# Will this change to a Trainium2 kernel pass its check?

The kernel runs 3 model parts in a row (whispe, codegen350, persimmon) on the 8 cores of one Trainium2 chip. It is written with Tile and Bass and kept as a source tree under src/, which a build step joins into one file. The check builds it, runs it in the instruction-level simulator with the race detector on, and compares the outputs with a reference. The source before the change passes.

## The change

~~~diff
--- a/src/common/sems.py
+++ b/src/common/sems.py
@@ -11,7 +11,7 @@
     rq sw t2 r1 rr vt vtt ve
     sq fa fu bc br be bs bu
     f3 y3
-    sent sent_p0 sent_p1 got0 got1 got20 got21 got22 got23 fin
+    sent sent_p0 sent_p1 got0 got0b got1 got20 got21 got22 got23 fin
 """.split()
 REMOTE = """
     hello
--- a/src/main.py
+++ b/src/main.py
@@ -17,7 +17,8 @@
     nc = tc.nc
     with ExitStack() as stack:
         K = Kit(tc, ins, outs, Arena(nc, stack), Sems(tc))
-        K.y0 = nc.dram_tensor("y0_rows", [768, 1024], BF, addr_space="Shared")
+        K.y0 = nc.dram_tensor("y0_rows", [512, 1024], BF, addr_space="Shared")
+        K.y0b = nc.dram_tensor("y0_last", [256, 1024], BF, addr_space="Shared")
         K.y1 = nc.dram_tensor("y1_rows", [512, 1024], BF, addr_space="Shared")
         K.y2 = [nc.dram_tensor(f"y2_cols{n}", [256, 512], BF, addr_space="Shared") for n in range(4)]
         layers(K)
--- a/src/schedule.py
+++ b/src/schedule.py
@@ -74,7 +74,7 @@
         qkv.keep(K, b, x)
 def whispe_rounds(K):
     A = first.HEADS
-    ahead = {(0, 0): (1, 1), (0, 3): (2, 0), (1, 0): (2, 1)}
+    ahead = {(0, 1): (1, 1), (0, 4): (2, 0), (1, 1): (2, 1)}
     for b in range(3):
         for k in range(6):
             attention.piece(K, A, b, b, k)
@@ -83,11 +83,11 @@
             if (b, k) in ahead:
                 r, T = ahead[b, k]
                 attention.score_half(K, A, r, r, T)
-            if (b, k) in ((0, 4), (1, 2)):
+            if (b, k) in ((0, 5), (1, 3)):
                 if b == 0:
                     K.pe.wait_ge(K.sem.colv, 1)
                 attention.maxima_row(K, A, b + 1, b + 1, bank=7)
-            if (b, k) == (1, 4):
+            if (b, k) == (1, 5):
                 tables.turn(K)
             if (b, k) == (2, 2):
                 oproj.turn(K, 0)
@@ -138,9 +138,9 @@
             quadnorm.combine(K, 3)
             norm2.finish(K, 0)
             fuse.chunk(K, 3)
+    quadnorm.turn(K, 3, 0)
     fuse.chunk(K, 4)
     ffn1.down_first(K, 2)
-    quadnorm.turn(K, 3, 0)
     out1.add(K, 1)
     norm2.read(K, 1)
     pieces1(K, 2)
@@ -154,9 +154,9 @@
         ffn1.deal(K, b, n)
 def codegen(K):
     A = second.HEADS
+    quadnorm.turn(K, 4, 1)
     qkv2.project(K, 0)
     qkv2.take(K, 0)
-    quadnorm.turn(K, 4, 1)
     qkv2.rotate(K, 0)
     qkv2.turn_values(K, 0)
     ffn2.up(K, 0, 0)
@@ -171,21 +171,21 @@
     heads2(K, 1)
     out1.send(K, 0)
     out1.send(K, 1)
-    for pair in range(2):
-        ffn2.up(K, 1, pair)
-        ffn2.gelu(K, 1, pair)
-    K.act.preload_act_table_set("exp_and_others")
+    ffn2.up(K, 1, 0)
+    ffn2.gelu(K, 1, 0)
     qkv2.wait_heads(K)
     attention.score_half(K, A, 3, 1, 0)
+    ffn2.up(K, 1, 1)
+    ffn2.gelu(K, 1, 1)
+    K.act.preload_act_table_set("exp_and_others")
+    attention.score_half(K, A, 3, 1, 1)
     ffn2.up(K, 0, 1, tiles=(0,))
-    attention.score_half(K, A, 3, 1, 1)
+    attention.maxima_row(K, A, 3, 1)
     ffn2.up(K, 0, 1, tiles=(1,))
-    attention.maxima_row(K, A, 3, 1)
-    out1.add(K, 2)
     attention.piece(K, A, 3, 1, 0)
     attention.piece(K, A, 3, 1, 1)
     K.pe.wait_ge(K.sem.ge, 18)
-    K.pe.wait_ge(K.sem.yq, 3)
+    K.pe.wait_ge(K.sem.hs, 5)
     attention.score_half(K, A, 4, 0, 0, banks=(0, 6))
     attention.piece(K, A, 3, 1, 2)
     attention.values(K, A, 3, 1, 0)
@@ -195,12 +195,14 @@
     attention.values(K, A, 3, 1, 2)
     attention.values(K, A, 3, 1, 3)
     ffn2.mixed(K, 1)
+    out1.add(K, 2)
     attention.maxima_row(K, A, 4, 0, bank=0)
     ffn2.down_first(K, 1)
     attention.piece(K, A, 4, 0, 0)
     attention.piece(K, A, 4, 0, 1)
     ffn2.turn_mix(K, 1)
     pieces2(K, 1)
+    K.pool.wait_ge(K.sem.r_p[3][1], exchange.HERE)
     out1.send(K, 2)
     attention.values(K, A, 4, 0, 0)
     attention.values(K, A, 4, 0, 1)
@@ -241,8 +243,7 @@
         if m == 2:
             out2.add(K, 0)
             out2.send(K, 0)
-    K.sp.wait_ge(K.sem.r_h[5], exchange.HERE)
-    landed_rows(K, K.sp, (0, 1, 2), K.sem.got0)
+    landed_rows(K, K.pool, (2,), K.sem.got0b)
     landed_rows(K, K.pool, (3, 4), K.sem.got1)
     for n in range(4):
         for T in range(2):
@@ -273,10 +274,11 @@
     stream.stream(K, first.load("wo0"), loads1.loads(K))
     stream.stream(K, second.load("wq"), loads2.loads(K))
     stream.stream(K, third.load("wu0"), loads3.loads(K))
+    landed_rows(K, K.sp, (0, 1), K.sem.got0)
 def layers(K):
     S, m = K.sem, K.mem
     prelude(K)
-    done = {(S.got0, 1): [K.y0[:, :]], (S.got1, 1): [K.y1[:, :]], **{(S.got2[n], 1): [K.y2[n][:, :]] for n in range(4)}, (S.fin, 2): [*(t[:] for t in m.placed), m.psum[:]]}
+    done = {(S.got0, 1): [K.y0[:, :]], (S.got0b, 1): [K.y0b[:, :]], (S.got1, 1): [K.y1[:, :]], **{(S.got2[n], 1): [K.y2[n][:, :]] for n in range(4)}, (S.fin, 2): [*(t[:] for t in m.placed), m.psum[:]]}
     with K.tc.tile_critical(name="layers", done=done):
         weights(K)
         whispe_heads(K)
@@ -285,7 +287,8 @@
         codegen(K)
         persimmon(K)
         finish(K)
-    K.sp.dma_start(out=K.outs[0][:, :], in_=K.y0[:, :])
+    K.sp.dma_start(out=K.outs[0][0:512, :], in_=K.y0[:, :])
+    K.sp.dma_start(out=K.outs[0][512:768, :], in_=K.y0b[:, :])
     K.sp.dma_start(out=K.outs[1][:, :], in_=K.y1[:, :])
     for n in range(4):
         K.sp.dma_start(out=K.outs[2][:, 512 * n : 512 * n + 512], in_=K.y2[n][:, :])
--- a/src/whispe/out.py
+++ b/src/whispe/out.py
@@ -5,5 +5,5 @@
     K.dve.wait_ge(K.sem.zc, b + 1)
     fold.output_rows(K, b, K.mem.z[:, b, :])
 def send(K, b):
-    fold.send_rows(K, b, K.y0[block(b), :])
+    fold.send_rows(K, b, K.y0[block(b), :] if b < 2 else K.y0b[:, :])
 
~~~

## Review

The diff reorders calls in src/schedule.py, splits y0 into y0 and y0b, and moves the landed_rows waits between the sp and pool queues. What order of calls does src/schedule.py have around the hunks of codegen?

~~~text
$ cat -n src/schedule.py | sed -n '150,229p'
150	    for n, T in ffn1.PIECES:
151	        ffn1.down(K, b, n, T)
152	def deal1(K, b):
153	    for n in range(2):
154	        ffn1.deal(K, b, n)
155	def codegen(K):
156	    A = second.HEADS
157	    qkv2.project(K, 0)
158	    qkv2.take(K, 0)
159	    quadnorm.turn(K, 4, 1)
160	    qkv2.rotate(K, 0)
161	    qkv2.turn_values(K, 0)
162	    ffn2.up(K, 0, 0)
163	    ffn2.gelu(K, 0, 0)
164	    for c in (5, 6, 7):
165	        fuse.chunk(K, c)
166	    K.pool.wait_ge(*quadnorm.arrived(K, 4))
167	    deal1(K, 2)
168	    K.pe.wait_ge(K.sem.rq, 2)
169	    K.pe.wait_ge(K.sem.ve, 1)
170	    consts.warm(K, 16, 2)
171	    heads2(K, 1)
172	    out1.send(K, 0)
173	    out1.send(K, 1)
174	    for pair in range(2):
175	        ffn2.up(K, 1, pair)
176	        ffn2.gelu(K, 1, pair)
177	    K.act.preload_act_table_set("exp_and_others")
178	    qkv2.wait_heads(K)
179	    attention.score_half(K, A, 3, 1, 0)
180	    ffn2.up(K, 0, 1, tiles=(0,))
181	    attention.score_half(K, A, 3, 1, 1)
182	    ffn2.up(K, 0, 1, tiles=(1,))
183	    attention.maxima_row(K, A, 3, 1)
184	    out1.add(K, 2)
185	    attention.piece(K, A, 3, 1, 0)
186	    attention.piece(K, A, 3, 1, 1)
187	    K.pe.wait_ge(K.sem.ge, 18)
188	    K.pe.wait_ge(K.sem.yq, 3)
189	    attention.score_half(K, A, 4, 0, 0, banks=(0, 6))
190	    attention.piece(K, A, 3, 1, 2)
191	    attention.values(K, A, 3, 1, 0)
192	    attention.piece(K, A, 3, 1, 3)
193	    attention.values(K, A, 3, 1, 1)
194	    attention.score_half(K, A, 4, 0, 1, banks=(0, 6))
195	    attention.values(K, A, 3, 1, 2)
196	    attention.values(K, A, 3, 1, 3)
197	    ffn2.mixed(K, 1)
198	    attention.maxima_row(K, A, 4, 0, bank=0)
199	    ffn2.down_first(K, 1)
200	    attention.piece(K, A, 4, 0, 0)
201	    attention.piece(K, A, 4, 0, 1)
202	    ffn2.turn_mix(K, 1)
203	    pieces2(K, 1)
204	    out1.send(K, 2)
205	    attention.values(K, A, 4, 0, 0)
206	    attention.values(K, A, 4, 0, 1)
207	    ffn2.mixed(K, 0)
208	    ffn2.gelu(K, 0, 1)
209	    ffn2.down_first(K, 0)
210	    ffn2.turn_mix(K, 0)
211	    out2.add(K, 1)
212	    norm3.read(K)
213	    for T in range(2):
214	        ffn2.down(K, 0, 0, T)
215	    quadnorm.combine(K, 5)
216	    norm3.finish(K)
217	    ffn2.down(K, 0, 1, 0)
218	    quadnorm.turn(K, 5, 2)
219	    ffn2.down(K, 0, 1, 1)
220	    for n in range(2):
221	        ffn2.deal(K, 0, n)
222	    out2.send(K, 1)
223	def heads2(K, b):
224	    qkv2.project(K, b)
225	    qkv2.take(K, b)
226	    qkv2.rotate(K, b)
227	    qkv2.turn_values(K, b)
228	def pieces2(K, b):
229	    for n in range(2):
~~~

Lines 171-204 of src/schedule.py show score_half of head set 3 placed after both ffn2.up calls, and line 188 waiting on yq 3 before score_half 4 takes banks 0 and 6. Which lines increment and wait on yq, hs, ge and r_p?

~~~text
$ grep -rnE 'sem\.(yq|hs|ge|r_p|got0|sq|r_h)\b|S\.(yq|hs|ge|r_p|r_h)\b' src
src/schedule.py:187:    K.pe.wait_ge(K.sem.ge, 18)
src/schedule.py:188:    K.pe.wait_ge(K.sem.yq, 3)
src/schedule.py:244:    K.sp.wait_ge(K.sem.r_h[5], exchange.HERE)
src/schedule.py:245:    landed_rows(K, K.sp, (0, 1, 2), K.sem.got0)
src/common/fold.py:6:        K.pe.wait_ge(S.yq, f)
src/common/fold.py:7:        K.pe.wait_ge(S.hs, f + 3 if f < 3 else f + 2)
src/common/fold.py:11:        K.pe.wait_ge(S.r_p[f][n], HERE)
src/common/fold.py:19:    K.dve.tensor_tensor(out=m.y[:, f, :], in0=m.bank(6)[:, 0:256], in1=residual, op=ALU.add).then_inc(S.yq, 1)
src/common/fold.py:21:    K.pool.wait_ge(K.sem.yq, f + 1)
src/common/quadnorm.py:45:    K.act.copy(out=m.hT[:, q, :], in_=out).then_inc(S.hs, 1)
src/common/quadnorm.py:46:    K.pool.wait_ge(S.hs, q + 1)
src/common/quadnorm.py:47:    gather(K, m.every[:, slot], m.hT[:, q, :], S.r_h[q])
src/common/quadnorm.py:53:    return K.sem.r_h[q], HERE
src/common/ffn.py:8:        K.pe.wait_ge(S.ge, t - 2)
src/common/ffn.py:14:    K.act.activation(out=halves_first(hid), in_=slot_of(K, t), func=ACT.Gelu_apprx_tanh, bias=bias).then_inc(K.sem.ge, 1)
src/whispe/ffn.py:22:    K.pe.wait_ge(S.ge, 4 * b + 2)
src/whispe/ffn.py:30:        K.pe.wait_ge(S.ge, 4 * b + 4)
src/whispe/ffn.py:38:    ffn.deal(K, b, n, mem.pe[:, b, :, half], mem.part[:, b % 2, :, half], S.r_p[b][n], (S.sent_p0, S.sent_p1)[b % 2])
src/whispe/oproj.py:20:        K.pe.wait_ge(S.hs, 1)
src/persimmon/fuse.py:27:    K.pe.wait_ge(S.ge, 20)
src/persimmon/norm.py:4:    K.dve.wait_ge(K.sem.yq, ROWS + 1)
src/persimmon/ffn.py:21:    K.act.activation(out=r, in_=ffn.slot_of(K, t), func=ACT.Relu, bias=mem.bup3[:, m : m + 1]).then_inc(S.ge, 1)
src/persimmon/ffn.py:22:    K.dve.wait_ge(S.ge, t + 1)
src/persimmon/ffn.py:29:        K.pe.wait_ge(K.sem.sq, 4)
src/persimmon/out.py:10:        K.pe.wait_ge(S.yq, 5)
src/persimmon/out.py:11:        K.pe.wait_ge(S.hs, 6)
src/codegen350/norm.py:3:    K.dve.wait_ge(K.sem.yq, b + 1)
src/codegen350/ffn.py:38:        K.pe.wait_ge(K.sem.ge, GELUS[b][pair])
src/codegen350/ffn.py:53:    ffn.deal(K, i, n, mem.pe[:, b, :, half], mem.part[:, b, :, half], S.r_p[i][n], (S.sent_p0, S.sent_p1)[b])
~~~

The grep showed yq raised at src/common/fold.py:19 and read at fold.py:6 and 21, hs raised at src/common/quadnorm.py:45, ge raised at src/common/ffn.py:14, and no r_p wait but fold.py:11. What does fold.py order on bank 6 and on the partial sums, and which waits stand before out1.add's matmuls?

~~~text
$ cat -n src/common/fold.py | sed -n '1,45p'
1	from src.common.exchange import HERE, place_rows
2	from src.common.kit import ALU, quarter, rows_of
3	def fold(K, f, slot, at):
4	    S, m, out = K.sem, K.mem, K.mem.bank(6)[:, 0:256]
5	    if f:
6	        K.pe.wait_ge(S.yq, f)
7	        K.pe.wait_ge(S.hs, f + 3 if f < 3 else f + 2)
8	    for j in range(4):
9	        K.pe.matmul(out[rows_of(j)], lhsT=m.ones[at : at + 1, 0:32], rhs=m.bd12[at : at + 1, quarter(j)], start=True, stop=False)
10	    for n in range(2):
11	        K.pe.wait_ge(S.r_p[f][n], HERE)
12	        for T in range(2):
13	            for j in (2 * n, 2 * n + 1):
14	                t = K.pe.matmul(out[rows_of(j)], lhsT=m.sel[:, T, :], rhs=m.pe[:, slot, T, quarter(j)], start=False, stop=T == 1)
15	    t.then_inc(S.fo, 1)
16	def output_rows(K, f, residual):
17	    S, m = K.sem, K.mem
18	    K.dve.wait_ge(S.fo, f + 1)
19	    K.dve.tensor_tensor(out=m.y[:, f, :], in0=m.bank(6)[:, 0:256], in1=residual, op=ALU.add).then_inc(S.yq, 1)
20	def send_rows(K, f, dst):
21	    K.pool.wait_ge(K.sem.yq, f + 1)
22	    place_rows(K, dst, K.mem.y[:, f, :], K.sem.r_y[f])
~~~

fold.py:4-15 shows fold's bias matmuls (line 9) writing bank 6 after waits on yq and hs for f above 0, and its later matmuls also after r_p, with no wait on a reader of attention scores. The diff puts out1.add 2 after score_half 4 with banks 0 and 6. Which lines define score_half, maxima_row and piece, and where are banks 0, 6 and 7 named?

~~~text
$ grep -rnE 'def (score_half|maxima_row|piece|values|slot_of|up|turn|add)\(|bank\(|banks?=|bank\b.*=' src
src/schedule.py:62:    attention.score_half(K, A, 0, 0, 1, banks=(4, 6), after=0)
src/schedule.py:89:                attention.maxima_row(K, A, b + 1, b + 1, bank=7)
src/schedule.py:189:    attention.score_half(K, A, 4, 0, 0, banks=(0, 6))
src/schedule.py:194:    attention.score_half(K, A, 4, 0, 1, banks=(0, 6))
src/schedule.py:198:    attention.maxima_row(K, A, 4, 0, bank=0)
src/common/arena.py:66:    def bank(self, i, n=1):
src/common/consts.py:54:    out = K.mem.bank(7).bitcast(BF)
src/common/consts.py:61:        K.pe.matmul(K.mem.bank(bank)[:, 0:128], lhsT=K.mem.ident[:], rhs=K.mem.ident[:], start=True, stop=True)
src/common/vectors.py:5:        K.pe.matmul(m.bank(a)[:, 0:256], lhsT=m.spread[rows_of(a)][0:4], rhs=m.vecq[rows_of(a)][0:4], start=True, stop=True).then_inc(S.tp4, 1)
src/common/vectors.py:8:        K.act.copy(out=m.tableq[:, a : a + 2, :], in_=m.bank(a, 2).rearrange("p (a c) -> p a c", a=2)[:, :, 0:256]).then_inc(S.tq4, 1)
src/common/vectors.py:11:    out = m.bank(7).bitcast(BF)
src/common/fold.py:4:    S, m, out = K.sem, K.mem, K.mem.bank(6)[:, 0:256]
src/common/fold.py:19:    K.dve.tensor_tensor(out=m.y[:, f, :], in0=m.bank(6)[:, 0:256], in1=residual, op=ALU.add).then_inc(S.yq, 1)
src/common/quadnorm.py:4:def chain_bank(K, q):
src/common/quadnorm.py:5:    return K.mem.bank(7 if q in (0, 2) else 6)
src/common/quadnorm.py:16:    K.pe.matmul(chain_bank(K, q)[:, 256:258], lhsT=m.quad[:].rearrange("k j t -> k (j t)"), rhs=m.mv[:, q, :], start=True, stop=True).then_inc(S.cmo, 1)
src/common/quadnorm.py:19:    mom = chain_bank(K, q)[:, 256:258]
src/common/quadnorm.py:37:def turn(K, q, slot):
src/common/quadnorm.py:39:    out = chain_bank(K, q).bitcast(BF)[:, 640:896]
src/common/attention.py:15:def score_half(K, A, r, b, T, banks=None, after=None):
src/common/attention.py:19:    out = [m.bank(banks[h], 2 if A.keys > 512 else 1) for h in range(2)]
src/common/attention.py:37:def maxima_row(K, A, r, b, bank=None):
src/common/attention.py:39:    out = m.bank(4 + n % 2 if bank is None else bank).bitcast(BF)[64:65, 0:512]
src/common/attention.py:48:def piece(K, A, r, b, k):
src/common/attention.py:50:    bank = m.bank(4 + n % 2)
src/common/attention.py:56:    K.pe.matmul(bank[:, 0:256], lhsT=m.ident[:], rhs=m.qn[:, 0:256], start=True, stop=True)
src/common/attention.py:59:        ins = K.pe.matmul(bank[:, at : 256 * h + 256], lhsT=m.ka[:, h, 128 * k : 128 * k + 128], rhs=m.qa[:, h, 256 * b + f : 256 * b + 256], start=True, stop=not diagonal)
src/common/attention.py:61:            ins = K.pe.matmul(bank[:, at : at + 128], lhsT=m.ident[:], rhs=m.mask_kq[:], start=False, stop=True)
src/common/attention.py:66:    both = bank.rearrange("k (h q) -> k h q", h=2)
src/common/attention.py:68:def values(K, A, r, b, k):
src/common/attention.py:70:    bank = m.bank(A.mix_bank)
src/common/attention.py:81:                bank[:, 65 * (2 * T + h) : 65 * (2 * T + h) + 65], lhsT=m.pT[:, n % 4, h, 128 * T : 128 * T + 128], rhs=m.v[:, k, h, :],
src/common/attention.py:87:    rows = m.bank(A.mix_bank)[:, 0:260].rearrange("q (g c) -> q g c", g=4)
src/common/ffn.py:3:def slot_of(K, t):
src/common/ffn.py:4:    return K.mem.bank(t % 4 // 2)[:, 256 * (t % 2) : 256 * (t % 2) + 256]
src/common/ffn.py:5:def up(K, t, m, weight, chunks, rhs):
src/common/ffn.py:22:            K.mem.bank(2 + d % 4), lhsT=l[:, 128 * T : 128 * T + 128], rhs=r[:, 512 * n : 512 * n + 512],
src/common/ffn.py:33:    (K.act.copy if T == 0 else K.dve.tensor_copy)(out=dst, in_=K.mem.bank(2 + d % 4)).then_inc((S.ea, S.ev)[T], 1)
src/whispe/config.py:4:HEADS = Attention(keys=768, causal=False, piece0={0: 0, 1: 6, 2: 12}, score_banks=(0, 2), mix_bank=6)
src/whispe/norm_in.py:23:    return K.mem.bank(2 * (b % 2), 2).bitcast(BF).rearrange("p (c t) -> p c t", c=8)
(66 lines in all)
~~~

The grep showed fold, chain banks 6 and 7, and attention.py:15-37 writing chosen banks, with attention.py:37-39 putting maxima_row in bank 4 + n % 2 or a given bank. What waits guard score_half, maxima_row, piece and values, and which readers release these banks?

~~~text
$ cat -n src/common/attention.py | sed -n '1,80p'
1	from dataclasses import dataclass
2	from src.common.kit import ACT, ALU, AX, BF, block, heads
3	SCALE = 0.125
4	@dataclass(frozen=True)
5	class Attention:
6	    keys: int
7	    causal: bool
8	    piece0: dict
9	    score_banks: tuple
10	    mix_bank: int
11	    def chunks(self, b):
12	        return min(2 * b + 2, self.keys // 128) if self.causal else self.keys // 128
13	    def first(self, b, k):
14	        return max(0, 128 * k - 256 * b) if self.causal else 0
15	def score_half(K, A, r, b, T, banks=None, after=None):
16	    S, m, banks = K.sem, K.mem, banks or A.score_banks
17	    q0 = 256 * b + 128 * T
18	    top = q0 + 128 if A.causal else A.keys
19	    out = [m.bank(banks[h], 2 if A.keys > 512 else 1) for h in range(2)]
20	    K.pe.wait_ge(S.mx, 4 * r + 2 * T if after is None else after)
21	    spans = [(k, min(top, k + 512)) for k in range(0, top, 512)]
22	    for k0, k1 in spans:
23	        for h in range(2):
24	            last = not A.causal and k1 == top
25	            ins = K.pe.matmul(out[h][:, k0:k1], lhsT=m.qn[heads(h), q0 : q0 + 128], rhs=m.kn[heads(h), k0:k1], start=True, stop=not A.causal or k1 < top)
26	            if last:
27	                ins.then_inc(S.sc, 1)
28	    if A.causal:
29	        for h in range(2):
30	            K.pe.matmul(out[h][:, q0:top], lhsT=m.ident[:], rhs=m.mask_qk[:], start=False, stop=True).then_inc(S.sc, 1)
31	    K.dve.wait_ge(S.sc, 4 * r + 2 * T + 2)
32	    width = 1024 if A.keys > 512 else 512
33	    step = (banks[1] - banks[0]) * 512 // width
34	    first = banks[0] * 512 // width
35	    both = m.psum[:].rearrange("q (x k) -> q x k", k=width)[:, first : first + step + 1 : step, 0:top]
36	    K.dve.tensor_reduce(out=m.mcol[:, r % 2, T::2], in_=both, axis=AX.X, op=ALU.max, negate=True).then_inc(S.mx, 2)
37	def maxima_row(K, A, r, b, bank=None):
38	    S, m, n = K.sem, K.mem, A.piece0[r]
39	    out = m.bank(4 + n % 2 if bank is None else bank).bitcast(BF)[64:65, 0:512]
40	    K.pe.wait_ge(S.mx, 4 * r + 4)
41	    if n >= 2 and bank is None:
42	        K.pe.wait_ge(S.ex, n - 1)
43	    for i in range(4):
44	        ins = K.pe.transpose(out[:, 128 * i : 128 * i + 128], m.mcol[:, r % 2, i : i + 1], m.ident[:])
45	    ins.then_inc(S.mr, 1)
46	    K.act.wait_ge(S.mr, r + 1)
47	    K.act.copy(out=m.qa[64:65, :, block(b)], in_=out.rearrange("o (h q) -> o h q", h=2)).then_inc(S.mq, 1)
48	def piece(K, A, r, b, k):
49	    S, m, n, f = K.sem, K.mem, A.piece0[r] + k, A.first(b, k)
50	    bank = m.bank(4 + n % 2)
51	    if k == 0:
52	        K.pe.wait_ge(S.mq, r + 1)
53	    if n >= 2:
54	        K.pe.wait_ge(S.ex, n - 1)
55	    diagonal = A.causal and 128 * k >= 256 * b
56	    K.pe.matmul(bank[:, 0:256], lhsT=m.ident[:], rhs=m.qn[:, 0:256], start=True, stop=True)
57	    for h in range(2):
58	        at = 256 * h + f
59	        ins = K.pe.matmul(bank[:, at : 256 * h + 256], lhsT=m.ka[:, h, 128 * k : 128 * k + 128], rhs=m.qa[:, h, 256 * b + f : 256 * b + 256], start=True, stop=not diagonal)
60	        if diagonal:
61	            ins = K.pe.matmul(bank[:, at : at + 128], lhsT=m.ident[:], rhs=m.mask_kq[:], start=False, stop=True)
62	    ins.then_inc(S.s2, 1)
63	    K.act.wait_ge(S.s2, n + 1)
64	    if n >= 4:
65	        K.act.wait_ge(S.av, n - 3)
66	    both = bank.rearrange("k (h q) -> k h q", h=2)
67	    K.act.activation(out=m.pT[:, n % 4, :, f:256], in_=both[:, :, f:256], func=ACT.Exp, scale=SCALE).then_inc(S.ex, 1)
68	def values(K, A, r, b, k):
69	    S, m, n = K.sem, K.mem, A.piece0[r] + k
70	    bank = m.bank(A.mix_bank)
71	    K.pe.wait_ge(S.ex, n + 1)
72	    if k == 0 and r:
73	        K.pe.wait_ge(S.mix, r)
74	        if r == 4:
75	            K.pe.wait_ge(S.mg, 4)
76	    for T in range(2):
77	        if A.causal and 128 * k >= 256 * b + 128 * (T + 1):
78	            continue
79	        for h in range(2):
80	            ins = K.pe.matmul(
~~~

attention.py:20 makes score_half wait on mx for earlier reads, and line 40 makes maxima_row wait for mx 20; fold.py:6-11 has no mx wait, so the moved out1.add 2 may overwrite bank 6 before the reduce at line 36 reads it. Do ffn2.mixed and its neighbours in src/codegen350/ffn.py wait on the vector engine in between?

~~~text
$ cat -n src/codegen350/ffn.py | sed -n '1,56p'
1	from src.codegen350.config import CHUNKS, HEADS, ROUND, load
2	from src.common import ffn, quadnorm
3	from src.common.attention import mix
4	from src.common.kit import BF, halves_first
5	from src.common.stream import landed
6	NUMBER = {(0, 0): 12, (1, 0): 14, (1, 1): 16, (0, 1): 18}
7	GELUS = {0: (14, 20), 1: (16, 18)}
8	def up(K, b, pair, tiles=(0, 1)):
9	    if (b, pair) == (0, 0):
10	        for j in range(4):
11	            K.pe.wait_ge(*landed(K, load(f"wu{j}")))
12	    for e in tiles:
13	        ffn.up(K, NUMBER[b, pair] + e, 2 * pair + e, K.mem.wu2, CHUNKS, lambda c: quadnorm.gathered(K, b, c))
14	def gelu(K, b, pair):
15	    K.act.wait_ge(K.sem.dn, 12)
16	    for e in range(2):
17	        m = 2 * pair + e
18	        ffn.gelu(K, NUMBER[b, pair] + e, K.mem.colb[:, 2 + e, 2 + pair : 3 + pair], K.mem.hid[:, b, m, :])
19	def turn_mix(K, b):
20	    S, m, r = K.sem, K.mem, ROUND[b]
21	    out = m.bank(HEADS.mix_bank).bitcast(BF)[:, 640:896]
22	    K.pe.wait_ge(S.mix, r + 1)
23	    for T in range(2):
24	        ins = K.pe.transpose(out[:, 128 * T : 128 * T + 128], m.mix[:, r, T, :], m.ident[:])
25	    ins.then_inc(S.mt, 1)
26	    K.act.wait_ge(S.mt, r + 1)
27	    K.act.copy(out=halves_first(m.mixT[:, b, :]), in_=out.rearrange("q (s T p) -> q s T p", s=8, T=2)).then_inc(S.mg, 1)
28	def mixed(K, b):
29	    mix(K, HEADS, ROUND[b], b)
30	def terms(K, b):
31	    return [(K.mem.hid[:, b, k, :], K.mem.wd2[:, k, :]) for k in range(4)], [(K.mem.mixT[:, b, :], K.mem.wo2)]
32	def down_first(K, b):
33	    i, hidden = ROUND[b], terms(K, b)[0]
34	    if i == 3:
35	        for name in ("wo", "wd0", "wd1", "wd2", "wd3"):
36	            K.pe.wait_ge(*landed(K, load(name)))
37	    for pair in range(2):
38	        K.pe.wait_ge(K.sem.ge, GELUS[b][pair])
39	        for T in range(2):
40	            ffn.down(K, i, 0, T, hidden[2 * pair : 2 * pair + 2], start=pair == 0, stop=False)
41	def down(K, b, n, T):
42	    S, mem, i = K.sem, K.mem, ROUND[b]
43	    if (n, T) == (0, 0):
44	        K.pe.wait_ge(S.mg, i + 1)
45	    if (i, n, T) == (3, 1, 0):
46	        K.pe.wait_ge(S.ex, 24)
47	    hidden, mixed_rows = terms(K, b)
48	    ffn.down(K, i, n, T, mixed_rows if n == 0 else hidden + mixed_rows, start=n > 0)
49	    sent = [((S.sent_p0, 64), (S.sent_p1, 32))[b]] if n == 0 else []
50	    ffn.keep(K, i, n, T, mem.part[:, b, T, 512 * n : 512 * n + 512], sent)
51	def deal(K, b, n):
52	    S, mem, i, half = K.sem, K.mem, ROUND[b], slice(512 * n, 512 * n + 512)
53	    ffn.deal(K, i, n, mem.pe[:, b, :, half], mem.part[:, b, :, half], S.r_p[i][n], (S.sent_p0, S.sent_p1)[b])
~~~

src/codegen350/ffn.py:28-29 shows mixed only calling attention.mix, and no matrix-engine wait on mx stands in that file. The open hazard is bank 6 columns 0:256 between attention.py:36 and fold.py:9. Which lines call fold.fold, name out1 and the attention of head set second, and where do the mx and r_y semaphores stand?

~~~text
$ grep -rnE 'fold\.fold|fold\(K|out1|mix_bank=|piece0=|ROUND =|(S|sem)\.(mx|r_y)\b|def mix\b|def landed_rows|K\.sp\.' src
src/schedule.py:20:from src.whispe import out as out1
src/schedule.py:63:    K.pe.wait_ge(K.sem.mx, 2)
src/schedule.py:132:    out1.add(K, 0)
src/schedule.py:144:    out1.add(K, 1)
src/schedule.py:172:    out1.send(K, 0)
src/schedule.py:173:    out1.send(K, 1)
src/schedule.py:184:    out1.add(K, 2)
src/schedule.py:204:    out1.send(K, 2)
src/schedule.py:244:    K.sp.wait_ge(K.sem.r_h[5], exchange.HERE)
src/schedule.py:258:def landed_rows(K, eng, folds, got):
src/schedule.py:260:        eng.wait_ge(K.sem.r_y[f], SHARED)
src/schedule.py:288:    K.sp.dma_start(out=K.outs[0][:, :], in_=K.y0[:, :])
src/schedule.py:289:    K.sp.dma_start(out=K.outs[1][:, :], in_=K.y1[:, :])
src/schedule.py:291:        K.sp.dma_start(out=K.outs[2][:, 512 * n : 512 * n + 512], in_=K.y2[n][:, :])
src/common/stream.py:6:            K.sp.wait_ge(*gate)
src/common/stream.py:8:            K.sp.wait_ge(ring[k % RING], 16 * (k // RING))
src/common/stream.py:10:            K.sp.wait_ge(ring[(k - depth) % RING], 16 * ((k - depth) // RING + 1))
src/common/stream.py:11:        K.sp.dma_start(out=dst, in_=src).then_inc(ring[k % RING], 16)
src/common/fold.py:3:def fold(K, f, slot, at):
src/common/fold.py:22:    place_rows(K, dst, K.mem.y[:, f, :], K.sem.r_y[f])
src/common/attention.py:20:    K.pe.wait_ge(S.mx, 4 * r + 2 * T if after is None else after)
src/common/attention.py:36:    K.dve.tensor_reduce(out=m.mcol[:, r % 2, T::2], in_=both, axis=AX.X, op=ALU.max, negate=True).then_inc(S.mx, 2)
src/common/attention.py:40:    K.pe.wait_ge(S.mx, 4 * r + 4)
src/common/attention.py:85:def mix(K, A, r, b):
src/whispe/config.py:4:HEADS = Attention(keys=768, causal=False, piece0={0: 0, 1: 6, 2: 12}, score_banks=(0, 2), mix_bank=6)
src/whispe/loads.py:11:    pid = K.sp.partition_id()
src/whispe/out.py:4:    fold.fold(K, b, b, 0)
src/codegen350/config.py:5:ROUND = {1: 3, 0: 4}
src/codegen350/config.py:6:HEADS = Attention(keys=512, causal=True, piece0={3: 18, 4: 22}, score_banks=(2, 3), mix_bank=7)
src/codegen350/out.py:6:    fold.fold(K, f, b, 32)
~~~

src/whispe/out.py:4 calls fold.fold with f equal to b, so out1.add 2 is fold f 2; src/codegen350/config.py:6 gives score_banks 2 and 3, mix_bank 7 and piece0 of 18 and 22. No fold line waits on mx. Does the rest of values and mix in src/common/attention.py place a matrix-engine wait on the vector engine before the fold?

~~~text
$ cat -n src/common/attention.py | sed -n '76,112p'
76	    for T in range(2):
77	        if A.causal and 128 * k >= 256 * b + 128 * (T + 1):
78	            continue
79	        for h in range(2):
80	            ins = K.pe.matmul(
81	                bank[:, 65 * (2 * T + h) : 65 * (2 * T + h) + 65], lhsT=m.pT[:, n % 4, h, 128 * T : 128 * T + 128], rhs=m.v[:, k, h, :],
82	                start=(k, T, h) == (0, 0, 0), stop=k == A.chunks(b) - 1, skip_group_check=True,
83	            )
84	    ins.then_inc(S.av, 1)
85	def mix(K, A, r, b):
86	    S, m = K.sem, K.mem
87	    rows = m.bank(A.mix_bank)[:, 0:260].rearrange("q (g c) -> q g c", g=4)
88	    K.dve.wait_ge(S.av, A.piece0[r] + A.chunks(b))
89	    K.dve.reciprocal(out=m.rsum[:].unsqueeze(2), in_=rows[:, :, 64:65]).then_inc(S.rs, 1)
90	    K.dve.wait_ge(S.rs, r + 1)
91	    out = m.mix[:, r].rearrange("q T (h c) -> q (T h) c", h=2)
92	    K.dve.tensor_tensor(out=out, in0=rows[:, :, 0:64], in1=m.rsum[:].unsqueeze(2).broadcast_to([128, 4, 64]), op=ALU.mult).then_inc(S.mix, 1)
~~~

The same lines left open the guards of the moved turn calls, since src/common/quadnorm.py:37-39 writes chain bank 6 for q 3 and 4 and line 45 raises hs. What waits stand in quadnorm.py before turn writes bank 6 and before gather overwrites the slot of m.every?

~~~text
$ cat -n src/common/quadnorm.py | sed -n '1,60p'
1	from src.common.exchange import HERE, gather
2	from src.common.kit import ALU, BF, EPS
3	DV0 = 12
4	def chain_bank(K, q):
5	    return K.mem.bank(7 if q in (0, 2) else 6)
6	def read(K, q, src):
7	    S, st, mv = K.sem, K.mem.stat[:, q, :], K.mem.mv[:, q, :]
8	    K.dve.bn_stats(out=st, in_=src).then_inc(S.dv, 1)
9	    K.dve.wait_ge(S.dv, DV0 + 4 * q + 1)
10	    K.dve.bn_aggr(out=mv, in_=st).then_inc(S.dv, 1)
11	    K.dve.wait_ge(S.dv, DV0 + 4 * q + 2)
12	    K.dve.scalar_tensor_tensor(out=mv[:, 1:2], in0=mv[:, 0:1], scalar=mv[:, 0:1], in1=mv[:, 1:2], op0=ALU.mult, op1=ALU.add).then_inc(S.cmb, 1)
13	def combine(K, q):
14	    S, m = K.sem, K.mem
15	    K.pe.wait_ge(S.cmb, q + 1)
16	    K.pe.matmul(chain_bank(K, q)[:, 256:258], lhsT=m.quad[:].rearrange("k j t -> k (j t)"), rhs=m.mv[:, q, :], start=True, stop=True).then_inc(S.cmo, 1)
17	def finish(K, q, src, gain=None, bias=None):
18	    S, m = K.sem, K.mem
19	    mom = chain_bank(K, q)[:, 256:258]
20	    cent, out, var, rstd = m.cent[:, q % 2, :], m.hq[:, q % 2, :], m.var[:, q : q + 1], m.rstd[:, q : q + 1]
21	    K.dve.wait_ge(S.cmo, q + 1)
22	    K.dve.tensor_scalar(out=var, in0=mom[:, 0:1], scalar1=mom[:, 0:1], scalar2=mom[:, 1:2], op0=ALU.mult, op1=ALU.subtract).then_inc(S.dv, 1)
23	    K.dve.wait_ge(S.dv, DV0 + 4 * q + 3)
24	    K.dve.tensor_scalar(out=var, in0=var, scalar1=-1.0, scalar2=EPS, op0=ALU.mult, op1=ALU.add).then_inc(S.vr, 1)
25	    K.pool.wait_ge(S.vr, q + 1)
26	    K.pool.tensor_tensor(out=rstd, in0=var, in1=m.half[:], op=ALU.pow).then_inc(S.pw, 1)
27	    if gain is not None:
28	        K.dve.scalar_tensor_tensor(out=cent, in0=src, scalar=mom[:, 0:1], in1=gain, op0=ALU.subtract, op1=ALU.mult).then_inc(S.dv, 1)
29	        K.dve.wait_ge(S.dv, DV0 + 4 * q + 4)
30	    K.dve.wait_ge(S.pw, q + 1)
31	    if q >= 2:
32	        K.dve.wait_ge(S.tq, q - 1)
33	    if gain is not None:
34	        K.dve.scalar_tensor_tensor(out=out, in0=cent, scalar=rstd, in1=bias, op0=ALU.mult, op1=ALU.add).then_inc(S.hq, 1)
35	    else:
36	        K.dve.tensor_scalar(out=out, in0=src, scalar1=mom[:, 0:1], scalar2=rstd, op0=ALU.subtract, op1=ALU.mult).then_inc(S.hq, 1)
37	def turn(K, q, slot):
38	    S, m = K.sem, K.mem
39	    out = chain_bank(K, q).bitcast(BF)[:, 640:896]
40	    K.pe.wait_ge(S.hq, q + 1)
41	    for u in range(2):
42	        t = K.pe.transpose(out[:, 128 * u : 128 * u + 128], m.hq[:, q % 2, u:256:2], m.ident[:])
43	    t.then_inc(S.tq, 1)
44	    K.act.wait_ge(S.tq, q + 1)
45	    K.act.copy(out=m.hT[:, q, :], in_=out).then_inc(S.hs, 1)
46	    K.pool.wait_ge(S.hs, q + 1)
47	    gather(K, m.every[:, slot], m.hT[:, q, :], S.r_h[q])
48	def gathered(K, slot, c):
49	    j, u = divmod(c, 2)
50	    at = 32 * (4 * u + j)
51	    return K.mem.every[:, slot, :, at : at + 32]
52	def arrived(K, q):
53	    return K.sem.r_h[q], HERE
~~~

attention.py:85-92 puts mix on the vector engine with no matrix-engine wait, so nothing read orders fold 2 after the reduce of line 36; quadnorm.py:40 and 44-47 guard turn by hq, tq and hs. Readers of m.every stay open. What does src/schedule.py put on the sp and pool queues in finish and weights?

~~~text
$ cat -n src/schedule.py | sed -n '228,287p'
228	def pieces2(K, b):
229	    for n in range(2):
230	        for T in range(2):
231	            ffn2.down(K, b, n, T)
232	        ffn2.deal(K, b, n)
233	def persimmon(K):
234	    fuse.bias_rows(K)
235	    fuse.bias_sum(K)
236	    for m in range(8):
237	        ffn3.up(K, m)
238	        if m % 2:
239	            ffn3.relu(K, m - 1)
240	            ffn3.relu(K, m)
241	        if m == 2:
242	            out2.add(K, 0)
243	            out2.send(K, 0)
244	    K.sp.wait_ge(K.sem.r_h[5], exchange.HERE)
245	    landed_rows(K, K.sp, (0, 1, 2), K.sem.got0)
246	    landed_rows(K, K.pool, (3, 4), K.sem.got1)
247	    for n in range(4):
248	        for T in range(2):
249	            ffn3.down_first(K, n, T)
250	            if n and T:
251	                out3.add(K, n - 1)
252	                out3.send(K, n - 1)
253	            if n >= 2 and T:
254	                out3.landed_on(K, K.dve, n - 2)
255	            ffn3.down(K, n, T)
256	    out3.add(K, 3)
257	    out3.send(K, 3)
258	def landed_rows(K, eng, folds, got):
259	    for f in folds:
260	        eng.wait_ge(K.sem.r_y[f], SHARED)
261	    eng.nop().then_inc(got, 1)
262	def finish(K):
263	    S = K.sem
264	    K.pool.wait_ge(S.sent, 23 * SENT)
265	    K.pool.wait_ge(S.sent_p0, 6 * SENT)
266	    K.pool.wait_ge(S.sent_p1, 4 * SENT)
267	    out3.landed_on(K, K.dve, 2)
268	    out3.landed_on(K, K.act, 3)
269	    K.pool.nop().then_inc(S.fin, 1)
270	    K.act.nop().then_inc(S.fin, 1)
271	def weights(K):
272	    stream.stream(K, 0, loads1.first_loads(K))
273	    stream.stream(K, first.load("wo0"), loads1.loads(K))
274	    stream.stream(K, second.load("wq"), loads2.loads(K))
275	    stream.stream(K, third.load("wu0"), loads3.loads(K))
276	def layers(K):
277	    S, m = K.sem, K.mem
278	    prelude(K)
279	    done = {(S.got0, 1): [K.y0[:, :]], (S.got1, 1): [K.y1[:, :]], **{(S.got2[n], 1): [K.y2[n][:, :]] for n in range(4)}, (S.fin, 2): [*(t[:] for t in m.placed), m.psum[:]]}
280	    with K.tc.tile_critical(name="layers", done=done):
281	        weights(K)
282	        whispe_heads(K)
283	        whispe_rounds(K)
284	        whispe_ffn(K)
285	        codegen(K)
286	        persimmon(K)
287	        finish(K)
~~~

Lines 271-275 show weights holding stream calls, so the appended got0 wait stands after them on sp, while lines 262-269 keep the pool queue's closing waits; r_y order between cores stays open. What calls in src/schedule.py lines 75-149 surround the moved whispe rounds and the moved quadnorm.turn 3?

~~~text
$ cat -n src/schedule.py | sed -n '75,149p'
75	def whispe_rounds(K):
76	    A = first.HEADS
77	    ahead = {(0, 0): (1, 1), (0, 3): (2, 0), (1, 0): (2, 1)}
78	    for b in range(3):
79	        for k in range(6):
80	            attention.piece(K, A, b, b, k)
81	            if k >= 2:
82	                attention.values(K, A, b, b, k - 2)
83	            if (b, k) in ahead:
84	                r, T = ahead[b, k]
85	                attention.score_half(K, A, r, r, T)
86	            if (b, k) in ((0, 4), (1, 2)):
87	                if b == 0:
88	                    K.pe.wait_ge(K.sem.colv, 1)
89	                attention.maxima_row(K, A, b + 1, b + 1, bank=7)
90	            if (b, k) == (1, 4):
91	                tables.turn(K)
92	            if (b, k) == (2, 2):
93	                oproj.turn(K, 0)
94	            if (b, k) == (2, 3):
95	                oproj.project(K, 0)
96	        attention.values(K, A, b, b, 4)
97	        attention.values(K, A, b, b, 5)
98	        if b == 0:
99	            exchange.wait_hello(K)
100	        oproj.deal_mix(K, b)
101	def whispe_ffn(K):
102	    quadnorm.combine(K, 0)
103	    oproj.finish(K, 0)
104	    oproj.turn(K, 1)
105	    quadnorm.turn(K, 0, 0)
106	    oproj.project(K, 1)
107	    quadnorm.combine(K, 1)
108	    oproj.finish(K, 1)
109	    consts.warm(K, 24, 0)
110	    for m in range(4):
111	        ffn1.up(K, 0, m)
112	        if m == 1:
113	            quadnorm.turn(K, 1, 1)
114	            oproj.turn(K, 2)
115	        if m == 2:
116	            oproj.project(K, 2)
117	    ffn1.down_first(K, 0)
118	    quadnorm.combine(K, 2)
119	    oproj.finish(K, 2)
120	    pieces1(K, 0)
121	    deal1(K, 0)
122	    for m in range(4):
123	        ffn1.up(K, 1, m)
124	        if m == 0:
125	            quadnorm.turn(K, 2, 2)
126	        if m % 2:
127	            fuse.chunk(K, m // 2)
128	    ffn1.down_first(K, 1)
129	    fuse.chunk(K, 2)
130	    pieces1(K, 1)
131	    deal1(K, 1)
132	    out1.add(K, 0)
133	    norm2.read(K, 0)
134	    fuse.columns(K)
135	    for m in range(4):
136	        ffn1.up(K, 2, m)
137	        if m == 1:
138	            quadnorm.combine(K, 3)
139	            norm2.finish(K, 0)
140	            fuse.chunk(K, 3)
141	    fuse.chunk(K, 4)
142	    ffn1.down_first(K, 2)
143	    quadnorm.turn(K, 3, 0)
144	    out1.add(K, 1)
145	    norm2.read(K, 1)
146	    pieces1(K, 2)
147	    quadnorm.combine(K, 4)
148	    norm2.finish(K, 1)
149	def pieces1(K, b):
~~~

Lines 86-91 show maxima_row on bank 7 and tables.turn two pieces later, a gap that the diff keeps while shifting both by one piece; lines 113-143 place turn 3 after pieces of slot 0. Which module is tables, and which lines wait on mq, colv or mr so that bank 7 is not overwritten after the maxima copy?

~~~text
$ grep -rnE 'tables\b|(S|sem)\.(mq|colv|mr|tp4|tq4)\b|bank\(7\)|K\.pe\.wait_ge\(S\.(tt|cm|tb)' src
src/schedule.py:7:from src.codegen350 import tables
src/schedule.py:30:    vectors.quad_tables(K)
src/schedule.py:31:    K.pe.wait_ge(K.sem.tq4, 2)
src/schedule.py:55:    tables.widen(K)
src/schedule.py:88:                    K.pe.wait_ge(K.sem.colv, 1)
src/schedule.py:91:                tables.turn(K)
src/common/consts.py:54:    out = K.mem.bank(7).bitcast(BF)
src/common/vectors.py:2:def quad_tables(K):
src/common/vectors.py:5:        K.pe.matmul(m.bank(a)[:, 0:256], lhsT=m.spread[rows_of(a)][0:4], rhs=m.vecq[rows_of(a)][0:4], start=True, stop=True).then_inc(S.tp4, 1)
src/common/vectors.py:7:        K.act.wait_ge(S.tp4, a + 2)
src/common/vectors.py:8:        K.act.copy(out=m.tableq[:, a : a + 2, :], in_=m.bank(a, 2).rearrange("p (a c) -> p a c", a=2)[:, :, 0:256]).then_inc(S.tq4, 1)
src/common/vectors.py:11:    out = m.bank(7).bitcast(BF)
src/common/vectors.py:17:    K.dve.tensor_copy(out=m.colb[:], in_=out[:, 0:128].rearrange("p (v r) -> p v r", v=4)[:, :, 0:24]).then_inc(S.colv, 1)
src/common/quadnorm.py:15:    K.pe.wait_ge(S.cmb, q + 1)
src/common/attention.py:45:    ins.then_inc(S.mr, 1)
src/common/attention.py:46:    K.act.wait_ge(S.mr, r + 1)
src/common/attention.py:47:    K.act.copy(out=m.qa[64:65, :, block(b)], in_=out.rearrange("o (h q) -> o h q", h=2)).then_inc(S.mq, 1)
src/common/attention.py:52:        K.pe.wait_ge(S.mq, r + 1)
src/whispe/ffn.py:11:            K.act.wait_ge(K.sem.colv, 1)
src/whispe/oproj.py:16:        K.pe.wait_ge(S.colv, 2)
src/whispe/oproj.py:48:        K.dve.wait_ge(K.sem.tq4, 2)
src/persimmon/fuse.py:26:    K.pe.wait_ge(S.mq, 5)
src/persimmon/fuse.py:40:    S, m, out = K.sem, K.mem, K.mem.bank(7)[:, 0:8]
src/codegen350/tables.py:15:    out = m.bank(7).bitcast(BF)
src/codegen350/tables.py:17:    K.pe.wait_ge(S.mq, 3)
src/codegen350/tables.py:26:    ins.then_inc(S.colv, 1)
src/codegen350/qkv.py:35:        K.pool.wait_ge(S.colv, 2)
src/codegen350/qkv.py:36:        K.dve.wait_ge(S.colv, 2)
~~~

The grep showed tables to be src/codegen350/tables.py, whose line 17 waits for mq 3, so bank 7 stays guarded after the shifted maxima copy. The decisive hazard is bank 6 between attention.py:36 and fold.py:9. Does the check report two unordered accesses there?

## Verdict

1. The change moves out1.add(K, 2) from before score_half 4 to after both halves and ffn2.mixed(K, 1), and replaces the yq 3 wait by hs 5.
2. Before, yq 3 came after the vector engine's read of bank 6 (fold.py:19), so the fold was finished with bank 6 before the scores used it.
3. Now score_half (4, 0, 1) writes columns 0:256 of banks 0 and 6; the reduce at attention.py:36 reads both on the vector engine and raises mx to 20.
4. fold.py:9 then writes bank 6, columns 0:256. The fold's waits are yq 2, hs 5 and r_p[2] (fold.py:6, 7, 11). The values calls in between wait on ex 21 and 22 (attention.py:71, piece0 18), and the exponentials precede that half in program order. mix places no matrix-engine wait. The wait for mx 20 stands in maxima_row (attention.py:40), after the fold.
5. hs 5 does cover the copy of turn 4 out of bank 6 (quadnorm.py:45), so the first half is guarded.
6. tables.turn waits for mq 3 (tables.py:17). Turns 3 and 4 wait for hq; fold 0 and 1 wait for r_p from all pieces of the earlier slots, likely enough for m.every.
7. The sp wait follows the last stream in weights. The r_p[3][1] wait on pool and the y0b stores were not traced across cores and stay open, likely harmless.
8. The risk that weighs most is step 4: the fold overwrites scores that the reduce may still read, a data race.

Forecast: data race.

## The check

~~~text
tile_stack_whispe_codegen350_persimmon.py: 33 modules, 1374 lines
E   concourse.bass_interp.WorkerRaceCondition: Worker process crashed during simulation: 1 (exit code 1), 2 (exit code 1), 3 (exit code 1), 4 (exit code 1), 5 (exit code 1), 6 (exit code 1), 7 (exit code 1), 8 (exit code 1)
E   Worker 1 raised bass_rust.PsumBankConflict: PSUM bank conflict (core 0): DVE READ(banks) and the earlier PE WRITE(banks) both use PSUM bank 6, partitions 0-31, and nothing orders them: the earlier instruction is PE instruction #936 and engine DVE is only synchronized with PE instructions through #929. Two engines may not access one 2048-byte PSUM bank within the same 32-partition quadrant at the same time, reads included and whether or not their bytes overlap (here partitions 0-31 on PE and 0-127 on DVE): the bank is one single-ported RAM per partition and the hardware does not arbitrate. On trn2 the NEFF runs to completion and NRT reports TRAINIUM_NC_ERROR_TYPE_PSUM_COLLISION (NRT_EXEC_COMPLETED_WITH_ERR, code 1004), a colliding read can return corrupted data and a colliding Activation or DVE write is mostly dropped; measured for every pairing of a PE write, an Activation read or write and a DVE read or write in one block, clean across quadrants and across banks. Order the two with a semaphore wait, or put them on different banks. (neuron-cc's scheduler fences such pairs, in a p
E   Prior Instruction I-2113 :  PE Matmult wait:S[hs]>=5 out=[dt.float32@banks_set+3072:[[4096, 32], [1, 256]]] in=[dt.bfloat16@timed_kernel/bd12_135_set:[[1024, 1], [1, 256]], dt.bfloat16@timed_kernel/ones_122_set:[[128, 1], [1, 32]]] start_tensor_calc=True stop_tensor_calc=False tile_size=(32, 32) tile_position=(0, 0)  layer=timed_kernel
E   Current Instruction I-2098 : DVE TensorReduce out=[dt.bfloat16@timed_kernel/mcol_151_set+1:[[8, 128], [2, 2]]] in=[dt.float32@banks_set:[[4096, 128], [3072, 2], [1, 256]]] op=AluOpType.max axis=AxisListType.X negate=True  update:S[mx]+=2 layer=timed_kernel
E   Prior WRITE AP: PhysicalAccessPattern(ap=[[4096, 32], [1, 256]], offset=3072, dtype=dt.float32, dynamic_ap_info=None, memref='banks', memsetref='banks_set', shape_register=None, bass_ap=None)
E   Current READ AP: PhysicalAccessPattern(ap=[[4096, 128], [3072, 2], [1, 256]], offset=0, dtype=dt.float32, dynamic_ap_info=None, memref='banks', memsetref='banks_set', shape_register=None, bass_ap=None)
E   Prior Instruction Traceback:
E     File "test_sim_stack_whispe_codegen350_persimmon.py", line 1161, in test_tile_stack_whispe_codegen350_persimmon
E       _rtest()
E     File "test_sim_stack_whispe_codegen350_persimmon.py", line 867, in test_tile_stack_whispe_codegen350_persimmon
E       _ret = tile_stack_whispe_codegen350_persimmon_kernel(tc, ins, outs)
E     File "src/main.py:24, in tile_stack_whispe_codegen350_persimmon_kernel
E       schedule__layers(K)
E     File "src/schedule.py:287, in schedule__layers
E       schedule__codegen(K)
E     File "src/schedule.py:198, in schedule__codegen
E       whispe_out__add(K, 2)
E     File "src/whispe/out.py:4, in whispe_out__add
E       common_fold__fold(K, b, b, 0)
E     File "src/common/fold.py:9, in common_fold__fold
E       K.pe.matmul(out[common_kit__rows_of(j)], lhsT=m.ones[at : at + 1, 0:32], rhs=m.bd12[at : at + 1, common_kit__quarter(j)], start=True, stop=False)
E   Current Instruction Traceback:
E     File "test_sim_stack_whispe_codegen350_persimmon.py", line 1161, in test_tile_stack_whispe_codegen350_persimmon
E       _rtest()
E     File "test_sim_stack_whispe_codegen350_persimmon.py", line 867, in test_tile_stack_whispe_codegen350_persimmon
E       _ret = tile_stack_whispe_codegen350_persimmon_kernel(tc, ins, outs)
E     File "src/main.py:24, in tile_stack_whispe_codegen350_persimmon_kernel
E       schedule__layers(K)
E     File "src/schedule.py:287, in schedule__layers
E       schedule__codegen(K)
E     File "src/schedule.py:194, in schedule__codegen
E       common_attention__score_half(K, A, 4, 0, 1, banks=(0, 6))
E     File "src/common/attention.py:36, in common_attention__score_half
E       K.dve.tensor_reduce(out=m.mcol[:, r % 2, T::2], in_=both, axis=common_kit__AX.X, op=common_kit__ALU.max, negate=True).then_inc(S.mx, 2)
E   (The other workers' errors are in this exception's `raised`, and on stderr.)
1 failed
~~~

## Finding the cause

The check names bank 6: the fold matmul of src/common/fold.py:9 called from line 198 of src/schedule.py, and the unordered vector read of attention.py:36 from line 194. A cure is an mx 20 wait ahead of the fold. Does the printed order leave maxima_row next to out1.add 2, so that its wait can come first?

~~~text
$ cat -n src/schedule.py | sed -n '172,226p'
172	    out1.send(K, 0)
173	    out1.send(K, 1)
174	    ffn2.up(K, 1, 0)
175	    ffn2.gelu(K, 1, 0)
176	    qkv2.wait_heads(K)
177	    attention.score_half(K, A, 3, 1, 0)
178	    ffn2.up(K, 1, 1)
179	    ffn2.gelu(K, 1, 1)
180	    K.act.preload_act_table_set("exp_and_others")
181	    attention.score_half(K, A, 3, 1, 1)
182	    ffn2.up(K, 0, 1, tiles=(0,))
183	    attention.maxima_row(K, A, 3, 1)
184	    ffn2.up(K, 0, 1, tiles=(1,))
185	    attention.piece(K, A, 3, 1, 0)
186	    attention.piece(K, A, 3, 1, 1)
187	    K.pe.wait_ge(K.sem.ge, 18)
188	    K.pe.wait_ge(K.sem.hs, 5)
189	    attention.score_half(K, A, 4, 0, 0, banks=(0, 6))
190	    attention.piece(K, A, 3, 1, 2)
191	    attention.values(K, A, 3, 1, 0)
192	    attention.piece(K, A, 3, 1, 3)
193	    attention.values(K, A, 3, 1, 1)
194	    attention.score_half(K, A, 4, 0, 1, banks=(0, 6))
195	    attention.values(K, A, 3, 1, 2)
196	    attention.values(K, A, 3, 1, 3)
197	    ffn2.mixed(K, 1)
198	    out1.add(K, 2)
199	    attention.maxima_row(K, A, 4, 0, bank=0)
200	    ffn2.down_first(K, 1)
201	    attention.piece(K, A, 4, 0, 0)
202	    attention.piece(K, A, 4, 0, 1)
203	    ffn2.turn_mix(K, 1)
204	    pieces2(K, 1)
205	    K.pool.wait_ge(K.sem.r_p[3][1], exchange.HERE)
206	    out1.send(K, 2)
207	    attention.values(K, A, 4, 0, 0)
208	    attention.values(K, A, 4, 0, 1)
209	    ffn2.mixed(K, 0)
210	    ffn2.gelu(K, 0, 1)
211	    ffn2.down_first(K, 0)
212	    ffn2.turn_mix(K, 0)
213	    out2.add(K, 1)
214	    norm3.read(K)
215	    for T in range(2):
216	        ffn2.down(K, 0, 0, T)
217	    quadnorm.combine(K, 5)
218	    norm3.finish(K)
219	    ffn2.down(K, 0, 1, 0)
220	    quadnorm.turn(K, 5, 2)
221	    ffn2.down(K, 0, 1, 1)
222	    for n in range(2):
223	        ffn2.deal(K, 0, n)
224	    out2.send(K, 1)
225	def heads2(K, b):
226	    qkv2.project(K, b)
~~~

The same output leaves open whether the first half of score_half 3, moved ahead of ffn2.up 1 1, still finds banks 2 and 3 released by the earlier down products. Which lines raise or wait on dn, ea, ev, fo, mg and mt in the source?

~~~text
$ grep -rnE '(S|sem)\.(dn|ea|ev|fo|mg|mt|mx|rot|kq|rr|r1|vt|vtt)\b|def wait_heads' src
src/schedule.py:63:    K.pe.wait_ge(K.sem.mx, 2)
src/common/fold.py:15:    t.then_inc(S.fo, 1)
src/common/fold.py:18:    K.dve.wait_ge(S.fo, f + 1)
src/common/attention.py:20:    K.pe.wait_ge(S.mx, 4 * r + 2 * T if after is None else after)
src/common/attention.py:36:    K.dve.tensor_reduce(out=m.mcol[:, r % 2, T::2], in_=both, axis=AX.X, op=ALU.max, negate=True).then_inc(S.mx, 2)
src/common/attention.py:40:    K.pe.wait_ge(S.mx, 4 * r + 4)
src/common/attention.py:75:            K.pe.wait_ge(S.mg, 4)
src/common/ffn.py:19:        K.pe.wait_ge((S.ea, S.ev)[T], e - 1)
src/common/ffn.py:26:        ins.then_inc(S.dn, 1)
src/common/ffn.py:32:    eng.wait_ge(S.dn, d + 1)
src/common/ffn.py:33:    (K.act.copy if T == 0 else K.dve.tensor_copy)(out=dst, in_=K.mem.bank(2 + d % 4)).then_inc((S.ea, S.ev)[T], 1)
src/common/ffn.py:36:    K.pool.wait_ge(S.ea, e + 1)
src/common/ffn.py:37:    K.pool.wait_ge(S.ev, e + 1)
src/whispe/ffn.py:15:            K.act.wait_ge(K.sem.dn, 4)
src/whispe/oproj.py:24:    ins.then_inc(S.mt, 1)
src/whispe/oproj.py:25:    K.dve.wait_ge(S.mt, b + 1)
src/whispe/oproj.py:26:    K.dve.tensor_copy(out=m.mixgT[:, b % 2], in_=out.rearrange("p (s t) -> p s t", s=8)).then_inc(S.mg, 1)
src/whispe/oproj.py:32:    K.pe.wait_ge(S.mg, b + 1)
src/persimmon/ffn.py:24:        K.dve.wait_ge(S.dn, 20)
src/persimmon/ffn.py:49:        K.pool.wait_ge(S.ea, 2 * BLOCK + n + 1)
src/persimmon/ffn.py:50:        K.pool.wait_ge(S.ev, 2 * BLOCK + n + 1)
src/persimmon/loads.py:15:        (m.bd3[:], row(w("b_down")), (S.dn, 12)),
src/codegen350/ffn.py:15:    K.act.wait_ge(K.sem.dn, 12)
src/codegen350/ffn.py:25:    ins.then_inc(S.mt, 1)
src/codegen350/ffn.py:26:    K.act.wait_ge(S.mt, r + 1)
src/codegen350/ffn.py:27:    K.act.copy(out=halves_first(m.mixT[:, b, :]), in_=out.rearrange("q (s T p) -> q s T p", s=8, T=2)).then_inc(S.mg, 1)
src/codegen350/ffn.py:44:        K.pe.wait_ge(S.mg, i + 1)
src/codegen350/qkv.py:10:        K.pe.wait_ge(S.ea, 6)
src/codegen350/qkv.py:11:        K.pe.wait_ge(S.ev, 6)
src/codegen350/qkv.py:26:        K.act.wait_ge(S.vtt, 1)
src/codegen350/qkv.py:31:    K.act.copy(out=m.turn_v[:], in_=m.bank(3)[:, 0:256]).then_inc(S.vt, 1)
src/codegen350/qkv.py:38:        K.pe.wait_ge(S.r1, 2)
src/codegen350/qkv.py:47:        K.dve.tensor_tensor(out=m.turn_1[:, x, :], in0=m.bank(4 + x)[:, 0:256], in1=m.sin[:, block(b)], op=ALU.mult).then_inc(S.r1, 1)
src/codegen350/qkv.py:48:        K.dve.wait_ge(S.r1, n + 1)
src/codegen350/qkv.py:50:        K.dve.tensor_tensor(out=(m.qn, m.kn)[x][:, block(b)], in0=m.turn_1[:, x, :], in1=m.turn_2[:, x, :], op=ALU.add).then_inc(S.rr, 1)
src/codegen350/qkv.py:53:        K.pool.wait_ge(S.rr, 2 * b + x + 1)
src/codegen350/qkv.py:59:    K.pe.wait_ge(S.vt, b + 1)
src/codegen350/qkv.py:64:    ins.then_inc(S.vtt, 1)
src/codegen350/qkv.py:65:    K.act.wait_ge(S.vtt, b + 1)
src/codegen350/qkv.py:67:def wait_heads(K):
(41 lines in all)
~~~

Lines 198-199 show out1.add 2 directly ahead of maxima_row 4, which waits for mx 20. The first half of set 3 now stands before the ge waits of ffn2.up 1 1, and src/codegen350/qkv.py:31 reads bank 3 on the activation engine. Do lines 1-75 of qkv.py order those readers before score_half?

~~~text
$ cat -n src/codegen350/qkv.py | sed -n '1,75p'
1	from src.codegen350.config import AUG0, CHUNKS, Q0, load
2	from src.common import quadnorm
3	from src.common.kit import ALU, BF, block, heads
4	from src.common.stream import landed
5	T0 = 3
6	def project(K, b):
7	    S, m = K.sem, K.mem
8	    K.pe.wait_ge(*quadnorm.arrived(K, 3 + b))
9	    if b == 0:
10	        K.pe.wait_ge(S.ea, 6)
11	        K.pe.wait_ge(S.ev, 6)
12	    else:
13	        K.pe.wait_ge(S.rq, 2)
14	        K.pe.wait_ge(S.ve, 1)
15	    outs = (m.bank(2)[:, 0:256], m.bank(2)[:, 256:512], m.bank(3)[:, 0:256])
16	    for out, w, name in zip(outs, (m.wq2, m.wk2, m.wv2), ("wq", "wk", "wv")):
17	        K.pe.wait_ge(*landed(K, load(name)))
18	        for c in range(CHUNKS):
19	            ins = K.pe.matmul(out, lhsT=w[:, c, :], rhs=quadnorm.gathered(K, b, c), start=c == 0, stop=c == CHUNKS - 1)
20	        ins.then_inc(S.q, 1)
21	def take(K, b):
22	    S, m = K.sem, K.mem
23	    if b:
24	        K.act.wait_ge(S.sw, 2)
25	        K.act.wait_ge(S.t2, T0 + 2)
26	        K.act.wait_ge(S.vtt, 1)
27	    for x in range(2):
28	        K.act.wait_ge(S.q, Q0 + 3 * b + 2)
29	        K.act.copy(out=m.turn_q[:, x, :], in_=m.bank(2)[:, 256 * x : 256 * x + 256]).then_inc(S.rq, 1)
30	    K.act.wait_ge(S.q, Q0 + 3 * b + 3)
31	    K.act.copy(out=m.turn_v[:], in_=m.bank(3)[:, 0:256]).then_inc(S.vt, 1)
32	def rotate(K, b):
33	    S, m = K.sem, K.mem
34	    if b == 0:
35	        K.pool.wait_ge(S.colv, 2)
36	        K.dve.wait_ge(S.colv, 2)
37	    else:
38	        K.pe.wait_ge(S.r1, 2)
39	        K.pool.wait_ge(S.aug, AUG0 + 4)
40	    for x in range(2):
41	        n = 2 * b + x
42	        K.pe.wait_ge(S.rq, n + 1)
43	        K.pe.matmul(m.bank(4 + x)[:, 0:256], lhsT=m.swap[:], rhs=m.turn_q[:, x, :], start=True, stop=True).then_inc(S.sw, 1)
44	        K.pool.wait_ge(S.rq, n + 1)
45	        K.pool.tensor_tensor(out=m.turn_2[:, x, :], in0=m.turn_q[:, x, :], in1=m.cos[:, block(b)], op=ALU.mult).then_inc(S.t2, 1)
46	        K.dve.wait_ge(S.sw, n + 1)
47	        K.dve.tensor_tensor(out=m.turn_1[:, x, :], in0=m.bank(4 + x)[:, 0:256], in1=m.sin[:, block(b)], op=ALU.mult).then_inc(S.r1, 1)
48	        K.dve.wait_ge(S.r1, n + 1)
49	        K.dve.wait_ge(S.t2, T0 + n + 1)
50	        K.dve.tensor_tensor(out=(m.qn, m.kn)[x][:, block(b)], in0=m.turn_1[:, x, :], in1=m.turn_2[:, x, :], op=ALU.add).then_inc(S.rr, 1)
51	    K.pool.wait_ge(S.t2, T0 + 2 * b + 2)
52	    for x, (src, dst) in enumerate(((m.qn, m.qa), (m.kn, m.ka))):
53	        K.pool.wait_ge(S.rr, 2 * b + x + 1)
54	        for h in range(2):
55	            K.pool.tensor_copy(out=dst[0:64, h, block(b)], in_=src[heads(h), block(b)]).then_inc(S.aug, 1)
56	def turn_values(K, b):
57	    S, m = K.sem, K.mem
58	    out = m.bank(3).bitcast(BF)[:, 512:768]
59	    K.pe.wait_ge(S.vt, b + 1)
60	    if b:
61	        K.pe.wait_ge(S.ve, 1)
62	    for T in range(2):
63	        ins = K.pe.transpose(out[:, 128 * T : 128 * T + 128], m.turn_v[:, 128 * T : 128 * T + 128], m.ident[:])
64	    ins.then_inc(S.vtt, 1)
65	    K.act.wait_ge(S.vtt, b + 1)
66	    K.act.copy(out=m.v[:, 2 * b : 2 * b + 2, :, 0:64], in_=out.rearrange("p (T h c) -> p T h c", T=2, h=2)).then_inc(S.ve, 1)
67	def wait_heads(K):
68	    S = K.sem
69	    K.pe.wait_ge(S.rr, 4)
70	    K.pe.wait_ge(S.aug, AUG0 + 8)
71	    K.pe.wait_ge(S.ve, 2)
~~~

qkv.py:67-71 answers yes: wait_heads waits for rr 4 and ve 2, which follow the readers of banks 2 and 3. The one named cause remains the order of out1.add 2 and maxima_row 4. Does the check pass once the mx 20 wait at attention.py:40 stands ahead of the fold?

The check names PSUM bank 6, partitions 0-31: the vector-engine reduce of attention.py:36, called from score_half (4, 0, 1) at src/schedule.py:194, reads the bank, and the bias matmul of fold.py:9, called from out1.add(K, 2) at line 198, writes it with no order between them. The fold waits for yq 2, hs 5 and r_p[2]; the values calls of lines 195 and 196 wait for ex 21 and 22, and mix adds no matrix-engine wait. The reduce raises mx to 20, for which maxima_row waits (attention.py:40), but it stands at line 199, one call too late. The change moved out1.add(K, 2) from ahead of the scores of set 4 to line 198.

~~~diff
--- a/src/schedule.py
+++ b/src/schedule.py
@@ -195,8 +195,8 @@
     attention.values(K, A, 3, 1, 2)
     attention.values(K, A, 3, 1, 3)
     ffn2.mixed(K, 1)
+    attention.maxima_row(K, A, 4, 0, bank=0)
     out1.add(K, 2)
-    attention.maxima_row(K, A, 4, 0, bank=0)
     ffn2.down_first(K, 1)
     attention.piece(K, A, 4, 0, 0)
     attention.piece(K, A, 4, 0, 1)
~~~

The matrix engine passes the wait for mx 20 in maxima_row before the fold writes bank 6, so the bank conflict should be gone. The check likely passes; a second hazard in the delayed fold or in the moved waits on y0 was not excluded.

~~~text
tile_stack_whispe_codegen350_persimmon.py: 33 modules, 1374 lines
Relative error of output 0 in the simulator: 3.332e-03
Relative error of output 1 in the simulator: 4.742e-03
Relative error of output 2 in the simulator: 5.692e-03
1 passed
~~~

The fix was run again with one part left out at a time (lines of the changed kernel):
- src/schedule.py:198: needed; without it: E   concourse.bass_interp.WorkerRaceCondition: Worker process crashed during simulation: 1 (exit code 1), 2 (exit code 1), 3 (exit code 1), 4 (exit code 1), 5 (exit code 1), 6 (exit code 1), 7 (exit c
- src/schedule.py:199: needed; without it: E   concourse.bass_interp.WorkerRaceCondition: Worker process crashed during simulation: 1 (exit code 1), 2 (exit code 1), 3 (exit code 1), 4 (exit code 1), 5 (exit code 1), 6 (exit code 1), 7 (exit c

## Why

In the changed kernel out1.add(K, 2) stood after score_half (4, 0, 1) and before maxima_row of set 4. The fold's bias matmul (src/common/fold.py:9) writes PSUM bank 6, which the vector-engine reduce of src/common/attention.py:36 reads before raising mx to 20. That matmul follows waits on yq 2 and hs 5 but none on mx 20; that wait (attention.py:40) stood one call later. Worker 1 raised PsumBankConflict naming these two instructions. With maxima_row moved ahead of out1.add, the check passed. The runs with one part left out drop or repeat maxima_row, and their cause is cut off, so they isolate nothing further.

In this kernel bank 6 held with the fold before the set 4 scores and a yq 3 wait between, or after the mx 20 wait; it failed with the fold between those scores and that wait.

Read before the verdict: src/schedule.py:150-229, src/common/fold.py:1-45, src/common/attention.py:1-80, src/codegen350/ffn.py:1-56, src/common/attention.py:76-112, src/common/quadnorm.py:1-60, src/schedule.py:228-287, src/schedule.py:75-149.
